# Will this change to a Trainium2 kernel pass its check?

The kernel runs 3 model parts in a row (loftr, citri, dsdec) on the 8 cores of one Trainium2 chip. It is written with Tile and Bass and kept as a source tree under src/, which a build step joins into one file. The check builds it, runs it in the instruction-level simulator with the race detector on, and compares the outputs with a reference. The source before the change passes.

## The change

~~~diff
--- a/src/citri/pool.py
+++ b/src/citri/pool.py
@@ -4,7 +4,7 @@
 from src.common.sync import wait
 from src.common.vectors import add_bias, of
 MEAN, SQUEEZE, EXCITE, ROWS = 0, 1, 3, (0, 3)
-def run(k, s):
+def run(k, s, piece):
     nc, v = k.nc, k.nc.vector
     ps = k.bank16(SQUEEZE)[:, 0:128]
     wait(v, s.pe(nc.tensor.transpose(ps, k["land_hsum"][:, :], k["ident"][:, :])))
@@ -20,10 +20,12 @@
     m = s.dve(v.scalar_tensor_tensor(k["mean16"][:, :], k["mean"][:, :], 1.0 / 1024, of(k, "citri_b_down0", 0, CHUNKS),
                                      ALU.mult, ALU.add))
     sq, ex = k.bank(SQUEEZE)[:, 0:1], k.bank(EXCITE)[:, 0:CHUNKS]
+    piece()
     wait(nc.tensor, m)
     m = chain(k, sq, [(k["w_sq"][:, c, :], k["mean16"][:, c:c + 1]) for c in range(CHUNKS)])
     wait(nc.scalar, s.pe(m))
     m = s.act(nc.scalar.activation(k["squeezed"][:, :], sq.to_broadcast([128, 128]), ACT.Relu, bias=of(k, "citri_b_sq0")))
+    piece()
     wait(nc.tensor, m)
     for c in range(CHUNKS):
         m = nc.tensor.matmul(ex[:, c:c + 1], k["w_ex"][:, 128 * c:128 * c + 128], k["squeezed"][:, 0:1], start=True, stop=True)
@@ -31,6 +33,7 @@
     m = s.dve(v.tensor_tensor(k["gate"][:, :], ex, of(k, "citri_b_ex0", 0, CHUNKS), ALU.add))
     wait(nc.scalar, m)
     m = s.act(nc.scalar.activation(k["gate"][:, :], k["gate"][:, :], ACT.Sigmoid))
+    piece()
     wait(v, m)
     return last, s.dve(v.tensor_tensor(k["gls"][:, :], k["gate"][:, :], of(k, "citri_ls0", 0, CHUNKS), ALU.mult))
 def rows(k, s):
--- a/src/dsdec/run.py
+++ b/src/dsdec/run.py
@@ -10,16 +10,14 @@
         cache.pieces(k, s, numbers, engines)
         warm.spin(k, spins, bank=cache.SPIN)
 def beside_states(k):
-    lists = cache.touched(range(4))
-    with Section(k, "cache_a", pe=lists["pe"] + " vec_rows2 b5", act=lists["act"], dve=lists["dve"] + " vecs2 b5") as s:
-        cache.pieces(k, s, range(4))
-        s.early(vectors.turn(k, s, vectors.SECOND, "vec_rows2", "vecs2", 5), "vecs2")
-        warm.spin(k, 9, bank=cache.SPIN)
+    with Section(k, "beside_states", pe="vec_rows2 ident ones b4 b5", dve="vecs2 b5") as s:
+        vectors.turn(k, s, vectors.SECOND, "vec_rows2", "vecs2", 5)
+        warm.spin(k, 8, bank=cache.SPIN)
 def turn_behind_norm(k):
-    with Section(k, "cache_b", pe="lat3 lat4 ident ones b3 b5 b6 b7", act="latT b7", dve="latT b5 b6") as s:
-        for i, engine, bank in ((7, "dve", 6), (8, "act", 7), (9, "dve", 5)):
+    with Section(k, "cache_b", pe="lat1 lat2 lat3 ident ones b3 b4 b5 b6 b7", act="latT b4 b7", dve="latT b5 b6") as s:
+        for i, engine, bank in ((3, "dve", 6), (4, "act", 7), (5, "dve", 5), (6, "act", 4)):
             cache.piece(k, s, i, engine, (), bank)
-        warm.spin(k, 3, bank=3)
+        warm.spin(k, 1, bank=3)
 def turn_uk(k):
     with Section(k, "dsdec_uk", pe="w_uk ident b6 b7", act="ukT b7", dve="ukT b6") as s:
         cache.keys_up(k, s)
@@ -29,13 +27,17 @@
 def query(k):
     with Section(k, "dsdec_query",
                  pe="ones land_hsum parts w_sq mean16 squeezed w_ex sqT ident hT1 w_qd0 w_qd1 w_kv qn ukT qnT qr "
-                    "b0 b1 b3 b4 b5 b6 b7",
-                 act="vecs2 squeezed gate xdT sqT qnT msg_q b1 b5 b6",
-                 dve="parts mean vecs2 mean16 gate gls y48 x48 xdT hT1 small qn kvs turns qc qs qr msg_q b0 b1 b3 b4 b7",
+                    "lat3 lat4 b0 b1 b2 b3 b4 b5 b6 b7",
+                 act="vecs2 squeezed gate xdT sqT qnT msg_q latT b1 b5 b6",
+                 dve="parts mean vecs2 mean16 gate gls y48 x48 xdT hT1 small qn kvs turns qc qs qr msg_q latT b0 b1 b3 b4 b5 b7",
                  pool="small half") as s:
-        last, gate = pool.run(k, s)
+        spare = iter(((7, "dve", 4), (8, "dve", 5), (9, "act", 6)))
+        def piece():
+            i, engine, bank = next(spare)
+            cache.piece(k, s, i, engine, (), bank)
+        last, gate = pool.run(k, s, piece)
         s.early(last, "w_down0 w_down1 w_down2 w_down3")
-        warm.spin(k, 6, bank=5)
+        warm.spin(k, 3, bank=2)
         absorb.run(k, s, *project.run(k, s, finish.kept(k, s, gate)))
 def wait_for_queries(k):
     lists = cache.touched(BESIDE_QUERIES)
--- a/src/loftr/keys.py
+++ b/src/loftr/keys.py
@@ -3,52 +3,61 @@
 from src.common.sync import wait
 from src.common.vectors import add_bias
 from src.loftr.config import CHUNKS, HEAD, ROWS, TAIL
-TILES = {"a": (0, ROWS), "b": (ROWS, TAIL)}
 BANKS = {"ka": 2, "kb": 3, "va": 4, "vb": 5}
+STATE = (0, 1, 6, 7)
+def groups(k, what):
+    return [(k.bank(BANKS[what])[TAIL * c:TAIL * c + TAIL, 0:128], slice(128 * c, 128 * c + 128)) for c in range(CHUNKS)]
 def project(k, s, what, ready):
-    first, rows = TILES[what[1]]
-    out, weight = k.bank(BANKS[what])[0:rows, :], k["w_" + what[0]]
+    weight = k["w_" + what[0]]
     wait(k.nc.tensor, *ready)
-    return s.pe(chain(k, out, [(k["hT"][:, c, first:first + rows], weight[:, c, :]) for c in range(CHUNKS)], start=False))
+    if what[1] == "a":
+        return s.pe(chain(k, k.bank(BANKS[what]), [(k["hT"][:, c, 0:ROWS], weight[:, c, :]) for c in range(CHUNKS)], start=False))
+    for c in range(CHUNKS):
+        for out, cols in groups(k, what):
+            m = k.nc.tensor.matmul(out, k["hT"][:, c, ROWS:ROWS + TAIL], weight[:, c, cols], start=False, stop=c == CHUNKS - 1)
+    return s.pe(m)
 def biases(k):
     for what, bank in BANKS.items():
-        rows = TILES[what[1]][1]
-        add_bias(k, k.bank(bank)[0:rows, :], "loftr_b_" + what[0], rows=rows)
+        if what[1] == "a":
+            add_bias(k, k.bank(bank), "loftr_b_" + what[0])
+        else:
+            for out, cols in groups(k, what):
+                add_bias(k, out, "loftr_b_" + what[0], rows=TAIL, cols=cols)
 def run(k, s, ready):
-    nc = k.nc
+    nc, v = k.nc, k.nc.vector
     done = {what: project(k, s, what, ready if what == "ka" else ()) for what in BANKS}
+    z = {"a": k.bank(BANKS["ka"]), "b": k.bank(BANKS["kb"])[:, 0:128]}
     low, expd, key = {}, {}, {}
-    for t, (_, rows) in TILES.items():
-        wait(nc.vector, done["k" + t])
-        low[t] = s.dve(nc.vector.tensor_scalar(k["km" + t][0:rows, :], k.bank(BANKS["k" + t])[0:rows, :], 0.0, None, ALU.min))
+    for t in "ab":
+        wait(v, done["k" + t])
+        low[t] = s.dve(v.tensor_scalar(k["km" + t][:, :], z[t], 0.0, None, ALU.min))
         wait(nc.scalar, low[t])
-        expd[t] = s.act(nc.scalar.activation(k["ke" + t][0:rows, :], k["km" + t][0:rows, :], ACT.Exp))
-    for t, (_, rows) in TILES.items():
-        wait(nc.vector, expd[t])
-        key[t] = s.dve(nc.vector.scalar_tensor_tensor(k["k" + t][0:rows, :], k.bank(BANKS["k" + t])[0:rows, :], 1.0,
-                                                      k["ke" + t][0:rows, :], ALU.add, ALU.max))
+        expd[t] = s.act(nc.scalar.activation(k["ke" + t][:, :], k["km" + t][:, :], ACT.Exp))
+    for t in "ab":
+        wait(v, expd[t])
+        key[t] = s.dve(v.scalar_tensor_tensor(k["k" + t][:, :], z[t], 1.0, k["ke" + t][:, :], ALU.add, ALU.max))
     wait(nc.scalar, done["va"])
     va = s.act(nc.scalar.copy(k["vxa"][:, :, 0:HEAD], k.bank(BANKS["va"]).rearrange("p (h e) -> p h e", e=HEAD)))
-    wait(nc.vector, done["vb"])
-    vb = s.dve(nc.vector.tensor_copy(k["vxb"][0:TAIL, :, 0:HEAD], k.bank(BANKS["vb"])[0:TAIL, :].rearrange("p (h e) -> p h e", e=HEAD)))
+    wait(v, done["vb"])
+    vb = s.dve(v.tensor_copy(k["vxb"][:, :, 0:HEAD], k.bank(BANKS["vb"])[:, 0:128].rearrange("p (h e) -> p h e", e=HEAD)))
     state(k, s, (key["a"], va), (key["b"], vb))
 def state(k, s, ready_a, ready_b):
-    nc = k.nc
-    out = [k.bank(b)[:, 0:260].rearrange("p (c n) -> p c n", c=2) for b in (0, 1)]
-    for t, ready in (("a", ready_a), ("b", ready_b)):
-        rows = TILES[t][1]
-        wait(nc.tensor, *ready)
-        for i in range(CHUNKS):
-            m = nc.tensor.matmul(out[i // 2][:, i % 2, :], k["k" + t][0:rows, 128 * i:128 * i + 128],
-                                 k["vx" + t][0:rows, 2 * i:2 * i + 2, :], start=t == "a" and i % 2 == 0,
-                                 stop=t == "b", skip_group_check=True)
-            if t == "b" and i % 2:
-                wait(nc.scalar if i == 3 else nc.vector, s.pe(m))
+    nc, out = k.nc, [k.bank(b)[:, 0:2 * (HEAD + 1)] for b in STATE]
+    wait(nc.tensor, *ready_a)
+    for i in range(CHUNKS):
+        nc.tensor.matmul(out[i], k["ka"][:, 128 * i:128 * i + 128], k["vxa"][:, 2 * i:2 * i + 2, :], start=True, stop=False)
+    wait(nc.tensor, *ready_b)
+    for i in range(CHUNKS):
+        rows = slice(TAIL * i, TAIL * i + TAIL)
+        m = nc.tensor.matmul(out[i], k["kb"][rows, :], k["vxb"][rows, :, :], start=False, stop=True)
+    m = s.pe(m)
     part = k["part"][:, :].rearrange("p (c n) -> p c n", c=CHUNKS)
-    for half in range(2):
+    wait(nc.vector, m)
+    wait(nc.scalar, m)
+    for i in (0, 2, 1, 3):
         for lo, cols in ((0, slice(0, 65)), (64, slice(65, 130))):
-            to, source = part[lo:lo + 64, 2 * half:2 * half + 2, :], out[half][lo:lo + 64, :, cols]
-            if half:
+            to, source = part[lo:lo + 64, i, :], out[i][lo:lo + 64, cols]
+            if i > 1:
                 s.act(nc.scalar.copy(to, source))
             else:
                 s.dve(nc.vector.tensor_copy(to, source))
--- a/src/loftr/norm_in.py
+++ b/src/loftr/norm_in.py
@@ -8,11 +8,12 @@
     a = norms.centre(k, s, outa, xa, k["stat_a"], root_a)
     b = norms.centre(k, s, outb, xb, k["stat_b"][0:SIDE], root_b)
     return a, b
-def turned(k, s, a, b, out, gain, bias, banks, ready_a, ready_b):
+def turned(k, s, a, b, out, gain, bias, banks, ready_a, ready_b, between=lambda: None):
     nc, marks = k.nc, []
     views = [k.bank16(bank)[:, 0:2 * TOKENS].rearrange("p (c t) -> p c t", c=2) for bank in banks]
     wait(nc.tensor, ready_a)
     turn.blocks(k, lambda c: views[c // 2][:, c % 2, 0:ROWS], a, range(4))
+    between()
     wait(nc.tensor, ready_b)
     for half, engine in enumerate((nc.vector, nc.scalar)):
         wait(engine, s.pe(turn.blocks(k, lambda c: views[half][:, c % 2, ROWS:TOKENS], b, (2 * half, 2 * half + 1), slice(0, SIDE))))
@@ -20,8 +21,8 @@
         affine = turn.affine_act if c > 1 else turn.affine_dve
         marks.append(affine(k, s, out[:, c, :], views[c // 2][:, c % 2, :], of(k, gain, c), of(k, bias, c)))
     return marks[1], marks[3]
-def first(k, s, a, b, *vectors):
+def first(k, s, a, b, vectors, between):
     for engine in (k.nc.scalar, k.nc.vector):
-        wait(engine, *vectors)
-    return turned(k, s, k["xna"], k["xnb"], k["hT"], "loftr_g_a", "loftr_b_a", (0, 1), a, b)
+        wait(engine, vectors)
+    return turned(k, s, k["xna"], k["xnb"], k["hT"], "loftr_g_a", "loftr_b_a", (0, 1), a, b, between)
 
--- a/src/loftr/plan.py
+++ b/src/loftr/plan.py
@@ -14,16 +14,16 @@
         Slot("land_state", (128, 8, LAND), BF16, w, 7392, "load", "state"),
         Slot("sx", (128, CHUNKS, 130), BF16, w, 11552, "load", "mix"),
         Slot("vxa", (128, HEADS, 65), BF16, w, 13600, "load", "keys"),
-        Slot("vxb", (128, HEADS, 65), BF16, w, 14656, "load", "keys"),
+        Slot("vxb", (128, 2, 65), BF16, w, 14656, "load", "keys"),
         Slot("ka", (128, 512), BF16, w, 15712, "keys", "keys"),
-        Slot("kb", (128, 512), BF16, w, 16736, "keys", "keys"),
+        Slot("kb", (128, 128), BF16, w, 16736, "keys", "keys"),
         Slot("mixT", (128, CHUNKS, TOKENS), BF16, w, 17760, "mix", "attn_out"),
         Slot("x2a", (128, 512), F32, w, 19136, "attn_out", "mlp"),
         Slot("x2b", (128, 512), F32, w, 21184, "attn_out", "mlp"),
         Slot("kma", (128, 512), F32, w, 23232, "keys", "keys"),
         Slot("kea", (128, 512), BF16, w, 25280, "keys", "keys"),
-        Slot("kmb", (128, 512), F32, w, 26304, "keys", "keys"),
-        Slot("keb", (128, 512), BF16, w, 28352, "keys", "keys"),
+        Slot("kmb", (128, 128), F32, w, 26304, "keys", "keys"),
+        Slot("keb", (128, 128), BF16, w, 28352, "keys", "keys"),
         Slot("qm", (128, CHUNKS, TOKENS), F32, w, 23232, "query", "query"),
         Slot("qe", (128, CHUNKS, TOKENS), BF16, w, 25984, "query", "query"),
         Slot("mixa", (128, 512), BF16, w, 23232, "mix", "mix"),
--- a/src/loftr/run.py
+++ b/src/loftr/run.py
@@ -8,26 +8,27 @@
 def front(k):
     with Section(k, "loftr_front",
                  pe="ones vec_rows tap_rows xna xnb hT ident pick bias w_k w_v ka kb vxa vxb b0 b1 b2 b3 b4 b5 b6 b7",
-                 act="primed half hT vecs kma kea kmb keb vxa part b1 b4",
-                 dve="xa xb stats statsb stat_a stat_b xna xnb vecs hT kma kmb kea keb ka kb vxb part b0 b2 b3 b5 b7",
+                 act="primed half hT vecs kma kea kmb keb vxa b1 b4 b6 b7",
+                 dve="xa xb stats statsb stat_a stat_b xna xnb vecs hT kma kmb kea keb ka kb vxb b0 b1 b2 b3 b5 b7",
                  pool="stat_a stat_b half") as s:
         warm.prime(k, s, ACT.Exp)
         warm.spin(k, 13, bank=6)
         normed = norm_in.normed(k, s, k["xa"][:, :], k["xb"][0:SIDE, :], k["xna"][:, :], k["xnb"][0:SIDE, :])
         early = vectors.turn(k, s, vectors.FIRST, "vec_rows", "vecs", 7)
+        warm.spin(k, 3, bank=6)
+        ready = norm_in.first(k, s, *normed, early, lambda: warm.spin(k, 2, bank=6))
         keys.biases(k)
         warm.spin(k, 3, bank=6)
-        ready = norm_in.first(k, s, *normed, early)
-        warm.spin(k, 2, bank=6)
-        s.early(vectors.turn(k, s, vectors.TAPS, "tap_rows", "taps", 7, early), "taps")
-        warm.spin(k, 2, bank=6)
         keys.run(k, s, ready)
+        s.early(("act", s.count["act"]), "part")
+        s.early(("dve", s.count["dve"]), "part")
+        s.early(vectors.turn(k, s, vectors.TAPS, "tap_rows", "taps", 5), "taps")
 def queries(k):
     with Section(k, "loftr_query", pe="hT w_q b2 b3", act="qm qe", dve="vecs b_q1 qm qe qT b2 b3") as s:
         query.run(k, s)
 def middle(k):
     with Section(k, "loftr_middle",
-                 pe="land_state ident sx qT mixa mixb mixT xa xb pick bias1 x2na x2nb h2T hidT xT_lo xT_hi un lat2 lat3 ones "
+                 pe="land_state ident sx qT mixa mixb mixT xa xb pick bias1 x2na x2nb h2T hidT xT_lo xT_hi un lat0 lat1 ones "
                     "b0 b1 b2 b3 b4 b5 b6 b7",
                  act="primed half sx mixT x2a x2b h2T hidT xT_hi edges cstat un hTc vecs2 latT b0 b1 b2 b3 b4 b5",
                  dve="sx inv mixa mixb mixT stats statsb stat_a stat_b x2na x2nb h2T x2a x2b ident taps diag_a xT_lo edges "
@@ -39,8 +40,10 @@
         def piece(*numbers, bank=None):
             for i in numbers:
                 pieces.append(cache.piece(k, s, i, "act", pieces[-1] if pieces else (), bank))
-        mixed = mix.run(k, s, state_in, lambda *read: (attn_out.start(k, *state_in, *read), piece(4), warm.spin(k, 2, bank=6)))
-        h2, x2 = attn_out.run(k, s, mixed, lambda: (warm.spin(k, 3, bank=6), piece(5), warm.spin(k, 3, bank=6)))
+        warm.spin(k, 4, bank=6)
+        mixed = mix.run(k, s, state_in, lambda *read: (attn_out.start(k, *state_in, *read), piece(0), warm.spin(k, 2, bank=6)))
+        h2, x2 = attn_out.run(k, s, mixed, lambda: (warm.spin(k, 3, bank=6), piece(1), warm.spin(k, 3, bank=6)))
+        warm.spin(k, 4, bank=6)
         hidden = mlp.up(k, s, h2)
         diag = taps.by_dve(k, s, 0)
         mlp.biases(k, x2)
@@ -58,7 +61,7 @@
         last = conv.convolve(k, s, 3)
         s.early(last, "diag_b")
         warm.spin(k, 3, bank=4)
-        piece(6, bank=2)
+        piece(2, bank=2)
         warm.spin(k, 3, bank=4)
         normed = conv.normed(k, s, first, last)
         s.early(normed[0], "b6 b7")
--- a/src/schedule.py
+++ b/src/schedule.py
@@ -47,15 +47,14 @@
 def first_layers(k):
     loads(k)
     loftr.front(k)
-    taps.by_pool(k, 2)
     gather(k, 0, k["land_state"][:, :, :], k["part"][:, :])
-    taps.by_pool(k, 3)
+    for c in (2, 3, 1):
+        taps.by_pool(k, c)
     k.stream.pause("land_state")
     lat = dsdec_load.cache(k)
-    k.stream.run("stream_loftr2", [lat[2], *loftr_load.weights(k, "w_mup", "w_mdown"), lat[3], lat[4]])
-    k.stream.run("stream_citri", citri_load.weights(k))
+    k.stream.run("stream_loftr2", loftr_load.weights(k, "w_mup", "w_mdown") + lat[2:4])
+    k.stream.run("stream_citri", citri_load.weights(k) + lat[4:5])
     loftr.queries(k)
-    taps.by_pool(k, 1)
     dsdec.beside_states(k)
     loftr.middle(k)
     dsdec.turn_behind_norm(k)
~~~

## Review

The change rewrites the key tail layout, cache turns and section lists. How do Section, wait, early and count work in src/common/sync.py?

~~~text
$ cat -n src/common/sync.py | sed -n '1,36p'
1	ENGINES = ("pe", "act", "dve", "pool")
2	def lines(tc):
3	    return {e: tc.alloc_semaphore(f"line_{e}") for e in ENGINES}
4	class Section:
5	    def __init__(self, k, name, **uses):
6	        self.k, self.uses, self.done = k, uses, {}
7	        self.count = dict.fromkeys(ENGINES, 0)
8	        self.guard = k.tc.tile_critical(name=name, done=self.done)
9	    def __enter__(self):
10	        self.guard.__enter__()
11	        return self
12	    def __exit__(self, *error):
13	        if error[0] is None:
14	            for e, names in self.uses.items():
15	                assert self.count[e], f"{e} has no mark"
16	                self.early((self.k.lines[e], self.count[e]), names)
17	            assert all(e in self.uses for e in ENGINES if self.count[e]), "an engine's tensors are not listed"
18	        return self.guard.__exit__(*error)
19	    def early(self, mark, names):
20	        mark = (self.k.lines.get(mark[0], mark[0]), mark[1]) if isinstance(mark[0], str) else mark
21	        self.done.setdefault(mark, []).extend(self.k[n][:] for n in names.split())
22	    def _mark(self, engine, inst):
23	        self.count[engine] += 1
24	        inst.then_inc(self.k.lines[engine], 1)
25	        return self.k.lines[engine], self.count[engine]
26	    def pe(self, inst):
27	        return self._mark("pe", inst)
28	    def act(self, inst):
29	        return self._mark("act", inst)
30	    def dve(self, inst):
31	        return self._mark("dve", inst)
32	    def pool(self, inst):
33	        return self._mark("pool", inst)
34	def wait(engine, *marks):
35	    for sem, count in marks:
36	        engine.wait_ge(sem, count)
~~~

src/common/sync.py lines 14 to 21 publish per-engine marks for listed tensors. In which order does src/schedule.py run sections, loads and taps, and what phase order does it set?

~~~text
$ cat -n src/schedule.py | sed -n '1,80p'
1	from src import outputs
2	from src.citri import load as citri_load
3	from src.citri import plan as citri_plan
4	from src.citri import run as citri
5	from src.citri import taps
6	from src.common import consts, vectors
7	from src.common.exchange import follow, gather, open_links, rows_from_first, scatter
8	from src.common.stream import Stream
9	from src.dsdec import load as dsdec_load
10	from src.dsdec import plan as dsdec_plan
11	from src.dsdec import run as dsdec
12	from src.loftr import load as loftr_load
13	from src.loftr import plan as loftr_plan
14	from src.loftr import run as loftr
15	ORDER = ["load", "norm_in", "keys", "cache", "query", "taps", "state", "mix", "attn_out", "mlp", "handover", "conv", "uk", "uk_out",
16	         "up", "down", "pool", "kept", "project", "absorb", "own_gate", "fresh", "scores", "context", "citri_out", "y1_out",
17	         "mix_d", "merge", "ffn_up", "ffn_down", "end"]
18	def slots():
19	    return consts.slots() + vectors.slots() + loftr_plan.slots() + citri_plan.slots() + dsdec_plan.slots()
20	def loads(k):
21	    nc, table = k.nc, consts.tables(k.nc)
22	    consts.load_cast(k, table)
23	    k.rank = nc.partition_id()
24	    own, side = loftr_load.rows(k)
25	    k.stream.group("rows_own", nc.sync, own)
26	    k.stream.group("rows_side", nc.scalar, side)
27	    k.stream.group("vectors_early", nc.sync, vectors.rows(k, "vec_rows", vectors.EARLY))
28	    k.stream.group("bias_early", nc.scalar, vectors.bias_rows(k, "bias"))
29	    k.stream.group("taps", nc.scalar, vectors.taps(k))
30	    k.stream.run("stream_loftr", loftr_load.weights(k, "w_k", "w_v", "w_q", "w_o") + dsdec_load.cache(k)[0:2])
31	    k.stream.group("vectors_late", nc.sync, vectors.rows(k, "vec_rows2", vectors.LATE)
32	                   + vectors.bias_rows(k, "bias1", "bias2"))
33	    k.stream.group("tables", nc.sync, consts.rest(k, table) + dsdec_load.constants(k))
34	    loftr_load.fills(k)
35	def run(k):
36	    with k.tc.manual_schedule():
37	        k.stream = Stream(k)
38	        outputs.landings(k)
39	        landings = [k[n][:] for n in ("land_state", "land_hsum", "x48", "land_kept", "y48")] + [k.rows0, k.tail0]
40	        with open_links(k, landings, 6) as k.links:
41	            first_layers(k)
42	        landings = [k[n][:] for n in ("land_q", "land_k", "land_c", "land_m", "land_x", "land_h", "land_y")]
43	        with open_links(k, landings + [k.rows1], 8) as k.links:
44	            last_layer(k)
45	def flat(k, name):
46	    return k[name][:, :, :].rearrange("p c t -> p (c t)")
47	def first_layers(k):
48	    loads(k)
49	    loftr.front(k)
50	    taps.by_pool(k, 2)
51	    gather(k, 0, k["land_state"][:, :, :], k["part"][:, :])
52	    taps.by_pool(k, 3)
53	    k.stream.pause("land_state")
54	    lat = dsdec_load.cache(k)
55	    k.stream.run("stream_loftr2", [lat[2], *loftr_load.weights(k, "w_mup", "w_mdown"), lat[3], lat[4]])
56	    k.stream.run("stream_citri", citri_load.weights(k))
57	    loftr.queries(k)
58	    taps.by_pool(k, 1)
59	    dsdec.beside_states(k)
60	    loftr.middle(k)
61	    dsdec.turn_behind_norm(k)
62	    rows_from_first(k, 2, flat(k, "x48"), flat(k, "x48s"))
63	    outputs.send_y0(k, 4)
64	    for odd in range(2):
65	        k.nc.scalar.dma_start(out=k["y0p"][64 * odd:64 * odd + 64, :], in_=k["y0a"][odd::2, :])
66	    k.stream.run("stream_query", dsdec_load.early(k))
67	    citri.hidden(k)
68	    gather(k, 1, k["land_hsum"][:, :], k["msg_hsum"][:, :], "R p f -> S (R p) f")
69	    dsdec.fill(k, "hT1", "sqT", "q32", "p32")
70	    scatter(k, 3, k["land_kept"][:, :, :], k["y48s"][:, :, :])
71	    gather(k, 5, k["y48"][:, :, :], k["land_kept"][:, 0, :], last=True)
72	    k.stream.pause("y48")
73	    k.stream.run("stream_gate", dsdec_load.cache(k)[5:6] + dsdec_load.rotations(k) + citri_load.scale(k) + dsdec_load.middle(k))
74	def last_layer(k):
75	    dsdec.turn_uk(k)
76	    dsdec.query(k)
77	    dsdec.fill(k, "xs", "mixTd", "hidTd")
78	    scatter(k, 0, k["land_q"][:, :, :], k["msg_q"][:, :, :])
79	    scatter(k, 1, k["land_k"][:, :, :], k["kvs"][:, :], "R (S j) f -> S j R f")
80	    dsdec.wait_for_queries(k)
~~~

src/schedule.py lines 47 to 61 place beside_states between loftr.queries and loftr.middle, and line 30 loads cache items 0 and 1 with the first weights. Which latent tile, which numbers and which banks does src/dsdec/cache.py use in piece, pieces and touched?

~~~text
$ cat -n src/dsdec/cache.py | sed -n '1,48p'
1	from src.common import warm
2	from src.common.sync import wait
3	from src.dsdec.config import LATC, OWN_HEADS, PASTC, SEQS
4	BANK, SPIN = {"dve": 6, "act": 7}, 4
5	PIECES = [(b, c) for b in range(SEQS) for c in range(0, LATC, 2)] + [(0, LATC), (2, LATC)]
6	def piece(k, s, i, engine, last=(), bank=None):
7	    nc, (b, c) = k.nc, PIECES[i]
8	    count = min(2, SEQS // 2 - b) if c == LATC else 2
9	    ps = k.bank16(bank or BANK[engine]).rearrange("p (x s e) -> p x s e", x=2, s=PASTC)[:, 0:count]
10	    wait(nc.tensor, *last)
11	    for x in range(count):
12	        for n in range(PASTC):
13	            source = k["rot"][:, b + x, n, :] if c == LATC else k[f"lat{b}"][:, n, 128 * (c + x):128 * (c + x) + 128]
14	            m = nc.tensor.transpose(ps[:, x, n, :], source, k["ident"][:, :])
15	    m = s.pe(m)
16	    out = k["rotT"][:, b:b + count, :] if c == LATC else k["latT"][:, b, c:c + 2, :]
17	    ps = ps.rearrange("p x s e -> p x (s e)")
18	    if engine == "act":
19	        wait(nc.scalar, m)
20	        return (s.act(nc.scalar.copy(out, ps)),)
21	    wait(nc.vector, m)
22	    return (s.dve(nc.vector.tensor_copy(out, ps)),)
23	def pieces(k, s, numbers, engines=("act", "dve"), spins=2):
24	    last = dict.fromkeys(engines, ())
25	    for n, i in enumerate(numbers):
26	        engine = engines[n % len(engines)]
27	        last[engine] = piece(k, s, i, engine, last[engine])
28	        warm.spin(k, spins, bank=SPIN)
29	    return last
30	def touched(numbers, engines=("act", "dve")):
31	    out = {"pe": {"ident", "ones", f"b{SPIN}"}}
32	    for n, i in enumerate(numbers):
33	        (b, c), engine = PIECES[i], engines[n % len(engines)]
34	        out["pe"] |= {"rot" if c == LATC else f"lat{b}", f"b{BANK[engine]}"}
35	        out.setdefault(engine, set()).update({"rotT" if c == LATC else "latT", f"b{BANK[engine]}"})
36	    return {engine: " ".join(sorted(names)) for engine, names in out.items()}
37	def keys_up(k, s, *ready):
38	    nc, marks = k.nc, []
39	    wait(nc.tensor, *ready)
40	    for h in range(OWN_HEADS):
41	        ps = k.bank16(BANK["act"] - h)[:, 0:512]
42	        for c in range(LATC):
43	            m = nc.tensor.transpose(ps[:, 128 * c:128 * c + 128], k["w_uk"][:, c, h, :], k["ident"][:, :])
44	        marks.append(s.pe(m))
45	    wait(nc.scalar, marks[1])
46	    s.act(nc.scalar.copy(k["ukT"][:, 0, :], k.bank16(BANK["act"])[:, 0:512]))
47	    wait(nc.vector, marks[1])
48	    s.dve(nc.vector.tensor_copy(k["ukT"][:, 1, :], k.bank16(BANK["act"] - 1)[:, 0:512]))
~~~

src/dsdec/cache.py lines 5 to 16 map piece numbers to lat tiles. What do the sections of src/dsdec/run.py list, and which numbers does BESIDE_QUERIES hold?

~~~text
$ cat -n src/dsdec/run.py | sed -n '1,62p'
1	from src.citri import finish, pool
2	from src.common import vectors, warm
3	from src.common.names import ACT
4	from src.common.sync import Section
5	from src.dsdec import absorb, cache, context, ffn, fresh, merge, project, scores
6	BESIDE_QUERIES = range(10, 14)
7	LATS = " ".join(f"lat{b}" for b in range(6))
8	def turn_cache(k, name, numbers, spins, engines=("act", "dve")):
9	    with Section(k, name, **cache.touched(numbers, engines)) as s:
10	        cache.pieces(k, s, numbers, engines)
11	        warm.spin(k, spins, bank=cache.SPIN)
12	def beside_states(k):
13	    lists = cache.touched(range(4))
14	    with Section(k, "cache_a", pe=lists["pe"] + " vec_rows2 b5", act=lists["act"], dve=lists["dve"] + " vecs2 b5") as s:
15	        cache.pieces(k, s, range(4))
16	        s.early(vectors.turn(k, s, vectors.SECOND, "vec_rows2", "vecs2", 5), "vecs2")
17	        warm.spin(k, 9, bank=cache.SPIN)
18	def turn_behind_norm(k):
19	    with Section(k, "cache_b", pe="lat3 lat4 ident ones b3 b5 b6 b7", act="latT b7", dve="latT b5 b6") as s:
20	        for i, engine, bank in ((7, "dve", 6), (8, "act", 7), (9, "dve", 5)):
21	            cache.piece(k, s, i, engine, (), bank)
22	        warm.spin(k, 3, bank=3)
23	def turn_uk(k):
24	    with Section(k, "dsdec_uk", pe="w_uk ident b6 b7", act="ukT b7", dve="ukT b6") as s:
25	        cache.keys_up(k, s)
26	def fill(k, *names):
27	    with Section(k, "fill_" + names[0], pool=" ".join(names)) as s:
28	        absorb.fill(k, s, *names)
29	def query(k):
30	    with Section(k, "dsdec_query",
31	                 pe="ones land_hsum parts w_sq mean16 squeezed w_ex sqT ident hT1 w_qd0 w_qd1 w_kv qn ukT qnT qr "
32	                    "b0 b1 b3 b4 b5 b6 b7",
33	                 act="vecs2 squeezed gate xdT sqT qnT msg_q b1 b5 b6",
34	                 dve="parts mean vecs2 mean16 gate gls y48 x48 xdT hT1 small qn kvs turns qc qs qr msg_q b0 b1 b3 b4 b7",
35	                 pool="small half") as s:
36	        last, gate = pool.run(k, s)
37	        s.early(last, "w_down0 w_down1 w_down2 w_down3")
38	        warm.spin(k, 6, bank=5)
39	        absorb.run(k, s, *project.run(k, s, finish.kept(k, s, gate)))
40	def wait_for_queries(k):
41	    lists = cache.touched(BESIDE_QUERIES)
42	    with Section(k, "dsdec_wait", pe=lists["pe"] + " pick bias2 squeezed w_ex xsel b0 b1 b3",
43	                 act=lists["act"] + " primed half b0 b3", dve=lists["dve"] + " xdT xsel xs yb ls yls sig y0p b1") as s:
44	        gate = pool.rows(k, s)
45	        s.early(gate, "sig")
46	        warm.prime(k, s, ACT.Exp)
47	        merge.residual(k, s)
48	        s.early(finish.own(k, s, gate), "y1")
49	        warm.spin(k, 2, bank=cache.SPIN)
50	        cache.pieces(k, s, BESIDE_QUERIES, spins=2)
51	def score(k):
52	    with Section(k, "dsdec_score", pe="ones q32 qd latT rotT new newT rotn rotnT ident b0 b1 b2 b3",
53	                 act="land_q land_k junk q32 qd p small b2", pool="small half",
54	                 dve="land_q land_k q32 small turns kc ks rotn g_c new newT rotnT dots owner spread b1 b2 b3") as s:
55	        ready = scores.operands(k, s)
56	        new = fresh.normed(k, s)
57	        dense = scores.dense(k, s)
58	        warm.spin(k, 2, bank=0)
59	        scores.past(k, s, 0, ready[0])
60	        turned = fresh.turned(k, s, *new)
61	        past = scores.past(k, s, 1, ready[1])
62	        scores.softmax(k, s, past, scores.new(k, s, dense, turned))
~~~

src/dsdec/run.py line 6 leaves numbers 10 to 13 for later, so the new numbers 0 to 9 are each turned once. One hazard is banks 4, 5 and 6 of the pieces in query against later users. Which banks does src/dsdec/absorb.py write, and which dve or act marks does the tensor engine wait for first?

~~~text
$ cat -n src/dsdec/absorb.py | sed -n '1,42p'
1	from src.common.sync import wait
2	from src.common.names import ALU
3	from src.dsdec.config import KV, LATC, NOPE, OWN_HEADS, PAD, PARTS, QUERY, ROT, SEQS, TOKENS
4	from src.dsdec.project import FRESH, OUT
5	from src.dsdec.rotate import rotate
6	TURNED, LATENT, ROTATED = 5, (6, 3), 4
7	def fill(k, s, *names):
8	    for name in names:
9	        s.pool(k.nc.gpsimd.memset(k[name][:, :, TOKENS:PAD] if name in ("hT1", "sqT") else k[name][:], 0.0))
10	def run(k, s, query, root, fresh):
11	    nc, v, a, factor = k.nc, k.nc.vector, k.nc.scalar, k["small"][:, 3:4]
12	    q = k.bank(OUT)[:, 0:QUERY]
13	    wait(v, query, root)
14	    m = s.dve(v.tensor_scalar(k["qn"][:, :], q[:, 0:NOPE], factor, None, ALU.mult))
15	    ps = k.bank16(TURNED)[:, 0:128]
16	    wait(nc.tensor, m)
17	    m = s.pe(nc.tensor.transpose(ps, k["qn"][:, :], k["ident"][:, :]))
18	    wait(a, m)
19	    m = s.act(a.copy(k["qnT"][:, :, :].rearrange("p h t -> p (h t)"), ps))
20	    wait(v, fresh)
21	    s.dve(v.tensor_scalar(k["kvs"][:, :], k.bank(FRESH)[0:TOKENS, 0:KV], k["small"][0:TOKENS, 3:4], None, ALU.mult))
22	    turned = rotate(k, s, q[:, NOPE:].rearrange("p (h e) -> p h e", e=32), 128, factor, k["qc"], k["qs"], k["qr"])
23	    wait(nc.tensor, m)
24	    msg = k["msg_q"][:, :, :].rearrange("p s (h c j) -> p s h c j", h=OWN_HEADS, c=PARTS)
25	    for h, bank in enumerate(LATENT):
26	        out = k.bank(bank)[:, 0:LATC * TOKENS].rearrange("p (c t) -> p c t", c=LATC)
27	        for c in range(LATC):
28	            m = nc.tensor.matmul(out[:, c, :], k["ukT"][:, h, 128 * c:128 * c + 128], k["qnT"][:, h, 0:TOKENS], start=True,
29	                                 stop=True)
30	        wait(a if h == 0 else v, s.pe(m))
31	        out = out.rearrange("p c (s j) -> p s c j", j=SEQS)
32	        if h == 0:
33	            s.act(a.copy(msg[:, :, h, 0:LATC, :], out))
34	        else:
35	            s.dve(v.tensor_copy(msg[:, :, h, 0:LATC, :], out))
36	    ps = k.bank16(ROTATED)[:, 0:128]
37	    wait(nc.tensor, turned)
38	    for copy in range(2):
39	        m = nc.tensor.transpose(ps[ROT * copy:ROT * copy + ROT], k["qr"][:, :, :].rearrange("p h e -> p (h e)"), k["ident"][:, :])
40	    wait(v, s.pe(m))
41	    ps = ps.rearrange("p (h t) -> p h t", h=OWN_HEADS)[:, :, 0:TOKENS].rearrange("p h (s j) -> p h s j", j=SEQS)
42	    s.dve(v.tensor_copy(msg[:, :, :, LATC, :].rearrange("p s h j -> p h s j"), ps))
~~~

Banks 5, 6 and 4 are reused in src/dsdec/absorb.py only after lines 16, 23 and 37 wait for dve or act marks later in program order than each piece, so that hazard closes. Other hazards are the partial-row groups in keys and the tap order. What do add_bias and turn do in src/common/vectors.py, with which start flags and banks?

~~~text
$ cat -n src/common/vectors.py | sed -n '1,60p'
1	from src.common.arena import Slot
2	from src.common.names import BF16, F32
3	from src.common.sync import wait
4	EARLY = {"loftr_g_a": 4, "loftr_b_a": 4, "loftr_b_q": 4}
5	LATE = {"loftr_g_m": 4, "loftr_b_m": 4, "loftr_b_mup": 8, "citri_g_a0": 8, "citri_b_a0": 8, "citri_b_up0": 16, "citri_b_down0": 8, "citri_b_sq0": 1, "citri_b_ex0": 8,
6	        "citri_ls0": 8, "dsdec_g_a": 16, "dsdec_g_m": 16, "spare": 1}
7	ROWS = EARLY | LATE
8	FIRST, SECOND = sum(EARLY.values()), sum(LATE.values())
9	TAPS = 11 * 8
10	BIAS = [("loftr_b_k", 0), ("loftr_b_v", 0), ("loftr_b_o", 0), ("loftr_b_mdown", 0), ("citri_b_down0", 0),
11	        ("citri_b_down0", 512), ("citri_b_ex0", 0), ("citri_b_ex0", 512)]
12	TABLES = {"bias": range(0, 2), "bias1": range(2, 4), "bias2": range(4, 8)}
13	def slots():
14	    c = "const"
15	    return [
16	        Slot("vec_rows", (128, 128), BF16, c, 2816, "load", "keys"),
17	        Slot("vec_rows2", (128, 128), BF16, c, 256, "load", "cache"),
18	        Slot("tap_rows", (128, 128), BF16, c, 3072, "load", "taps"),
19	        Slot("vecs", (128, FIRST), F32, c, 3328, "load", "end"),
20	        Slot("vecs2", (128, SECOND), F32, c, 3392, "load", "end"),
21	        Slot("taps", (128, TAPS), F32, c, 3840, "load", "mlp"),
22	        Slot("bias", (2, 512), BF16, c, 4256, "load", "keys"),
23	        Slot("bias1", (2, 512), BF16, "latt", 27648, "load", "mlp"),
24	        Slot("bias2", (4, 512), BF16, c, 1536, "load", "own_gate"),
25	    ]
26	def of(k, name, i=0, count=1):
27	    at = i
28	    for n, rows in ROWS.items():
29	        if n == name:
30	            break
31	        at += rows
32	    tile, at = ("vecs", at) if name in EARLY else ("vecs2", at - FIRST)
33	    return k[tile][:, at:at + count]
34	def add_bias(k, out, name, i=0, rows=128, cols=slice(0, 512)):
35	    r = BIAS.index((name, 512 * i))
36	    name, n = table(r), len(TABLES[table(r)])
37	    return k.nc.tensor.matmul(out, k["pick"][0:n, r - TABLES[name][0], 0:rows], k[name][:, cols], start=True, stop=False)
38	def table(r):
39	    return next(name for name, rows in TABLES.items() if r in rows)
40	def rows(k, slot, names):
41	    out, at = [], 0
42	    for name in names:
43	        source = k.ins["citri_b_sq0" if name == "spare" else name][:].rearrange("(r c) -> r c", c=128)
44	        out.append((slot, k[slot][at:at + ROWS[name], :], source))
45	        at += ROWS[name]
46	    return out
47	def bias_rows(k, *tables):
48	    out = []
49	    for name in tables:
50	        for at, r in enumerate(TABLES[name]):
51	            source = k.ins[BIAS[r][0]][BIAS[r][1]:BIAS[r][1] + 512]
52	            out.append((name, k[name][at:at + 1, :], source.rearrange("(r c) -> r c", r=1)))
53	    return out
54	def taps(k):
55	    return [("tap_rows", k["tap_rows"][0:TAPS, :], k.ins["citri_taps0"][:, :].rearrange("j (c e) -> (j c) e", e=128))]
56	def turn(k, s, rows, source, out, bank, *ready):
57	    nc, turned = k.nc, k.bank16(bank)
58	    wait(nc.tensor, *ready)
59	    wait(nc.vector, s.pe(nc.tensor.transpose(turned[:, 0:rows], k[source][0:rows, :], k["ident"][0:rows, 0:rows])))
60	    return s.dve(nc.vector.tensor_copy(k[out][:, :], turned[:, 0:rows]))
~~~

src/common/vectors.py line 37 starts each bias with start=True over the rows and columns given, so four starts now fall in one bank on different partitions. Where is TAIL set, and who fills vxb and vxa in src?

~~~text
$ grep -rnE 'TAIL|SIDE =|SIDE,|vxb|"vxa"|ROWS, |"kb"|"kmb"|"keb"|tile_position' src
src/citri/config.py:1:ROWS, HALO, TAPS = 128, 5, 11
src/citri/conv.py:1:from src.citri.config import EPS, ROWS, TAPS, chunk
src/common/consts.py:11:        Slot("pick", (ROWS, ROWS, 128), BF16, c, 512, FIRST, LAST),
src/common/consts.py:24:    pick = np.repeat(np.eye(ROWS, dtype=np.float32)[:, :, None], 128, axis=2)
src/loftr/mix.py:3:from src.loftr.config import CHUNKS, HEAD, ROWS, SIDE, TOKENS
src/loftr/mix.py:4:TILES = {"a": (0, ROWS, (0, 1)), "b": (ROWS, SIDE, (2, 3))}
src/loftr/mix.py:45:            m = nc.tensor.transpose(ps[:, c, ROWS:TOKENS], k["mixb"][0:SIDE, cols], k["ident"][0:SIDE, 0:SIDE])
src/loftr/handover.py:3:from src.loftr.config import HALO, ROWS, SIDE, TAIL
src/loftr/handover.py:7:    left, right = ROWS + TAIL, ROWS + TAIL + HALO
src/loftr/handover.py:13:        m = nc.tensor.transpose(ps[:, c, ROWS:ROWS + SIDE], k["y0b"][0:SIDE, cols], k["ident"][0:SIDE, 0:SIDE])
src/loftr/config.py:1:ROWS, TAIL, HALO = 128, 32, 5
src/loftr/config.py:2:SIDE = TAIL + 2 * HALO
src/loftr/norm_in.py:4:from src.loftr.config import EPS, ROWS, SIDE, TOKENS
src/loftr/norm_in.py:7:    root_b = norms.statistics(k, s, [xb], k["statsb"][0:SIDE], k["stat_b"][0:SIDE, :], EPS, [ready_b])
src/loftr/plan.py:16:        Slot("vxa", (128, HEADS, 65), BF16, w, 13600, "load", "keys"),
src/loftr/plan.py:17:        Slot("vxb", (128, HEADS, 65), BF16, w, 14656, "load", "keys"),
src/loftr/plan.py:19:        Slot("kb", (128, 512), BF16, w, 16736, "keys", "keys"),
src/loftr/plan.py:25:        Slot("kmb", (128, 512), F32, w, 26304, "keys", "keys"),
src/loftr/plan.py:26:        Slot("keb", (128, 512), BF16, w, 28352, "keys", "keys"),
src/loftr/run.py:10:                 pe="ones vec_rows tap_rows xna xnb hT ident pick bias w_k w_v ka kb vxa vxb b0 b1 b2 b3 b4 b5 b6 b7",
src/loftr/run.py:12:                 dve="xa xb stats statsb stat_a stat_b xna xnb vecs hT kma kmb kea keb ka kb vxb part b0 b2 b3 b5 b7",
src/loftr/run.py:16:        normed = norm_in.normed(k, s, k["xa"][:, :], k["xb"][0:SIDE, :], k["xna"][:, :], k["xnb"][0:SIDE, :])
src/loftr/attn_out.py:5:from src.loftr.config import CHUNKS, ROWS, SIDE
src/loftr/attn_out.py:6:TILES = {"a": (0, ROWS), "b": (ROWS, SIDE)}
src/loftr/attn_out.py:24:    a, b = norm_in.normed(k, s, k.bank(BANKS["a"]), k.bank(BANKS["b"])[0:SIDE, :], k["x2na"][:, :], k["x2nb"][0:SIDE, :],
src/loftr/load.py:3:from src.loftr.config import HALO, ROWS, TAIL
src/loftr/load.py:6:    side = [(0, TAIL, rank * TAIL + 1024), (TAIL, HALO, (rank * ROWS + 1024 - HALO) % 1024),
src/loftr/load.py:7:            (TAIL + HALO, HALO, rank * ROWS + ROWS)]
src/loftr/load.py:8:    return ([("xa", k["xa"][:, :], x[bass.ds(rank * ROWS, ROWS), :])],
src/loftr/load.py:15:    nc.gpsimd.memset(k["vxa"][:, :, 64:65], 1.0)
src/loftr/load.py:16:    nc.gpsimd.memset(k["vxb"][:, :, 64:65], 1.0)
src/loftr/keys.py:5:from src.loftr.config import CHUNKS, HEAD, ROWS, TAIL
src/loftr/keys.py:6:TILES = {"a": (0, ROWS), "b": (ROWS, TAIL)}
src/loftr/keys.py:7:BANKS = {"ka": 2, "kb": 3, "va": 4, "vb": 5}
src/loftr/keys.py:31:    va = s.act(nc.scalar.copy(k["vxa"][:, :, 0:HEAD], k.bank(BANKS["va"]).rearrange("p (h e) -> p h e", e=HEAD)))
src/loftr/keys.py:33:    vb = s.dve(nc.vector.tensor_copy(k["vxb"][0:TAIL, :, 0:HEAD], k.bank(BANKS["vb"])[0:TAIL, :].rearrange("p (h e) -> p h e", e=HEAD)))
src/dsdec/plan.py:3:from src.dsdec.config import (CHUNKS, HID, KV, LATC, OWN_HEADS, PAD, PART, PARTS, PASTC, QUERY, ROWS, SEQS, SLICE, TOKENS)
src/dsdec/plan.py:62:        Slot("dots", (ROWS, SEQS), F32, d, 23968, "scores", "scores"),
src/dsdec/plan.py:63:        Slot("spread", (ROWS, SEQS), BF16, d, 24000, "scores", "context"),
src/dsdec/plan.py:65:        Slot("p", (ROWS, 512), BF16, d, 24224, "scores", "context"),
(58 lines in all)
~~~

src/loftr/config.py line 1 sets TAIL to 32, so rows start at 0, 32, 64 and 96. Which rule in docs limits the start partition of a matmul operand or output to 0, 32, 64 or 96?

~~~text
$ grep -rnE 'tile_position|tile_size|row group|start partition|base partition|zero region|pending.zero|skip_group_check' docs
(library or docs, not printed)
~~~

The psum page counts clearing and groups per bank and 32-partition quadrant. By the tensor engine page, can row tiles finish out of order?

~~~text
$ cat -n docs/trainium-docs/engines/01-tensor-engine.md | sed -n '384,446p'
(library or docs, not printed)
~~~

The tensor page says matmuls end in order and row tiles need banks of their own, which STATE gives. Before the pool taps can be judged their placement must be seen: schedule line 50 moves from ahead of the gather to behind it, line 52 was behind it already, and line 58 moves up from behind loftr.queries to join them. What does src/citri/taps.py write in by_pool and by_dve?

~~~text
$ cat -n src/citri/taps.py | sed -n '1,19p'
1	from src.citri.config import HALF, TAPS
2	from src.common.names import ALU
3	from src.common.sync import Section
4	def diag(k, c):
5	    return k["diag_a" if c < 2 else "diag_b"][:, c % 2]
6	def by_pool(k, c):
7	    with Section(k, f"citri_taps{c}", pool="ident taps " + ("diag_a" if c < 2 else "diag_b")) as s:
8	        shape = [128, TAPS, 128]
9	        for h in range(2):
10	            taps = k["taps"][:, :].rearrange("p (j h c) -> p j h c", j=TAPS, h=2)[:, :, h, c:c + 1]
11	            s.pool(k.nc.gpsimd.tensor_tensor(diag(k, c)[:, :, 128 * h:128 * h + 128],
12	                                             k["ident"][:, :].unsqueeze(1).to_broadcast(shape), taps.to_broadcast(shape), ALU.mult))
13	def by_dve(k, s, c):
14	    for j in range(TAPS):
15	        for h in range(2):
16	            tap = 8 * j + HALF * h + c
17	            m = k.nc.vector.tensor_scalar(diag(k, c)[:, j, 128 * h:128 * h + 128], k["ident"][:, :], k["taps"][:, tap:tap + 1],
18	                                          None, ALU.mult)
19	    return s.dve(m)
~~~

src/citri/taps.py line 5 makes chunk 1 write diag_a, now ahead of loftr.queries. Which bytes and first phase does src/citri/plan.py give diag_a and diag_b?

~~~text
$ cat -n src/citri/plan.py | sed -n '1,42p'
1	from src.citri.config import CHUNKS, HALF, HIDDEN, KEPT, TAPS
2	from src.common.arena import Slot
3	from src.common.names import BF16, F32
4	def slots():
5	    w, c = "work", "const"
6	    halves = (128, HALF // 2, 138)
7	    out = [Slot(f"w_up{i}", (128, CHUNKS, 512), BF16, "cup", 8192 * i, "load", "up") for i in range(4)]
8	    out += [Slot(f"w_down{i}", (128, 4, 1024), BF16, "cdown", 8192 * i, "load", "pool") for i in range(4)]
9	    return out + [
10	        Slot("xT_lo", halves, BF16, w, 15712, "handover", "conv"),
11	        Slot("xT_hi", halves, BF16, w, 16288, "handover", "conv"),
12	        Slot("diag_a", (128, 2, TAPS, 256), BF16, "wa", 0, "taps", "conv"),
13	        Slot("diag_b", (128, 2, TAPS, 256), BF16, "diag", 0, "taps", "conv"),
14	        Slot("un", (128, CHUNKS, 128), BF16, w, 0, "conv", "conv"),
15	        Slot("cstats", (128, 12), F32, w, 23040, "conv", "conv"),
16	        Slot("cstat", (128, 3), F32, w, 23104, "conv", "conv"),
17	        Slot("hTc", (128, CHUNKS, 128), BF16, w, 2048, "conv", "up"),
18	        Slot("hidc", (128, HIDDEN, 128), BF16, w, 4096, "up", "down"),
19	        Slot("hsum", (128, HIDDEN), BF16, c, 2752, "up", "up"),
20	        Slot("hsum32", (128, HIDDEN), F32, c, 4192, "up", "up"),
21	        Slot("msg_hsum", (HIDDEN, 128), BF16, w, 24768, "up", "up"),
22	        Slot("land_hsum", (128, 128), BF16, c, 6432, "load", "pool"),
23	        Slot("parts", (128, 8, HIDDEN), BF16, w, 25024, "pool", "pool"),
24	        Slot("mean", (128, CHUNKS), F32, c, 2784, "pool", "pool"),
25	        Slot("yb", (128, 1024), BF16, w, 8192, "down", "citri_out"),
26	        Slot("y1", (128, 1024), BF16, w, 10240, "citri_out", "y1_out"),
27	        Slot("squeezed", (128, 128), BF16, w, 12288, "pool", "own_gate"),
28	        Slot("mean16", (128, CHUNKS), BF16, w, 12544, "pool", "pool"),
29	        Slot("y0p", (128, 512), BF16, w, 12576, "conv", "citri_out"),
30	        Slot("ls", (128, 1024), BF16, w, 16896, "down", "citri_out"),
31	        Slot("sig", (128, 1024), BF16, w, 18944, "own_gate", "citri_out"),
32	        Slot("yls", (128, 1024), BF16, w, 20992, "own_gate", "citri_out"),
33	        Slot("y48s", (128, CHUNKS, KEPT), BF16, w, 23552, "down", "down"),
34	        Slot("x48s", (128, HALF, KEPT), BF16, w, 24320, "handover", "conv"),
35	        Slot("x48", (128, HALF, KEPT), BF16, w, 29696, "load", "kept"),
36	        Slot("y48", (128, CHUNKS, KEPT), BF16, w, 30720, "load", "kept"),
37	        Slot("land_kept", (128, 8, KEPT), BF16, w, 31488, "load", "kept"),
38	        Slot("gate", (128, CHUNKS), F32, w, 24704, "pool", "kept"),
39	        Slot("gls", (128, CHUNKS), F32, w, 24736, "pool", "kept"),
40	        Slot("w_sq", (128, CHUNKS, 128), BF16, "gate", 0, "load", "pool"),
41	        Slot("w_ex", (128, 1024), BF16, "gate", 2048, "load", "own_gate"),
42	    ]
~~~

src/citri/plan.py line 12 puts diag_a at wa 0 with first phase taps, which schedule line 15 sets after query. Which weight of src/loftr/plan.py lies in wa from 0 on, and is it w_q that loftr.queries still reads after by_pool(1)?

~~~text
$ cat -n src/loftr/plan.py | sed -n '1,49p'
1	from src.common.arena import Slot
2	from src.common.names import BF16, F32
3	from src.loftr.config import CHUNKS, HEADS, HIDDEN, LAND, TOKENS
4	def slots():
5	    w = "work"
6	    return [
7	        Slot("xa", (128, 512), BF16, w, 0, "load", "attn_out"),
8	        Slot("xb", (128, 512), BF16, w, 1024, "load", "attn_out"),
9	        Slot("xna", (128, 512), BF16, w, 2048, "norm_in", "norm_in"),
10	        Slot("xnb", (128, 512), BF16, w, 3072, "norm_in", "norm_in"),
11	        Slot("hT", (128, CHUNKS, TOKENS), BF16, w, 4096, "norm_in", "query"),
12	        Slot("qT", (128, CHUNKS, TOKENS), BF16, w, 5472, "query", "mix"),
13	        Slot("part", (128, LAND), BF16, w, 6848, "keys", "state"),
14	        Slot("land_state", (128, 8, LAND), BF16, w, 7392, "load", "state"),
15	        Slot("sx", (128, CHUNKS, 130), BF16, w, 11552, "load", "mix"),
16	        Slot("vxa", (128, HEADS, 65), BF16, w, 13600, "load", "keys"),
17	        Slot("vxb", (128, HEADS, 65), BF16, w, 14656, "load", "keys"),
18	        Slot("ka", (128, 512), BF16, w, 15712, "keys", "keys"),
19	        Slot("kb", (128, 512), BF16, w, 16736, "keys", "keys"),
20	        Slot("mixT", (128, CHUNKS, TOKENS), BF16, w, 17760, "mix", "attn_out"),
21	        Slot("x2a", (128, 512), F32, w, 19136, "attn_out", "mlp"),
22	        Slot("x2b", (128, 512), F32, w, 21184, "attn_out", "mlp"),
23	        Slot("kma", (128, 512), F32, w, 23232, "keys", "keys"),
24	        Slot("kea", (128, 512), BF16, w, 25280, "keys", "keys"),
25	        Slot("kmb", (128, 512), F32, w, 26304, "keys", "keys"),
26	        Slot("keb", (128, 512), BF16, w, 28352, "keys", "keys"),
27	        Slot("qm", (128, CHUNKS, TOKENS), F32, w, 23232, "query", "query"),
28	        Slot("qe", (128, CHUNKS, TOKENS), BF16, w, 25984, "query", "query"),
29	        Slot("mixa", (128, 512), BF16, w, 23232, "mix", "mix"),
30	        Slot("mixb", (128, 512), BF16, w, 24256, "mix", "mix"),
31	        Slot("inv", (128, 2, HEADS), F32, w, 25280, "mix", "mix"),
32	        Slot("b_q1", (128, 4), F32, w, 29376, "load", "query"),
33	        Slot("stats", (128, 12), F32, w, 29440, "norm_in", "mlp"),
34	        Slot("stat_a", (128, 2), F32, w, 29504, "norm_in", "mlp"),
35	        Slot("stat_b", (128, 2), F32, w, 29536, "norm_in", "mlp"),
36	        Slot("statsb", (128, 12), F32, w, 29568, "norm_in", "mlp"),
37	        Slot("x2na", (128, 512), BF16, w, 2048, "attn_out", "attn_out"),
38	        Slot("x2nb", (128, 512), BF16, w, 3072, "attn_out", "attn_out"),
39	        Slot("h2T", (128, CHUNKS, TOKENS), BF16, w, 4096, "attn_out", "mlp"),
40	        Slot("hidT", (128, HIDDEN, TOKENS), BF16, w, 5472, "mlp", "mlp"),
41	        Slot("y0a", (128, 512), BF16, w, 13600, "mlp", "down"),
42	        Slot("y0b", (128, 512), BF16, w, 14656, "mlp", "down"),
43	        Slot("w_q", (128, 4, 512), BF16, "wa", 0, "load", "query"),
44	        Slot("w_k", (128, 4, 512), BF16, "wa", 4096, "load", "keys"),
45	        Slot("w_v", (128, 4, 512), BF16, "wa", 8192, "load", "keys"),
46	        Slot("w_o", (128, 4, 512), BF16, "wa", 12288, "load", "attn_out"),
47	        Slot("w_mup", (128, 4, 1024), BF16, "wa", 16384, "load", "mlp"),
48	        Slot("w_mdown", (128, 8, 512), BF16, "wa", 24576, "load", "mlp"),
49	    ]
~~~

w_q fills wa 0 to 4096 (4 x 512 x 2 bytes), while chunk 1 of diag_a starts at 11 x 256 x 2 = 5632 and ends at 11264, given TAPS 11, so by_pool(1) misses w_q. src/common/warm.py, src/loftr/mlp.py and src/loftr/state.py stay unread. Does the changed kernel pass the check?

## Verdict

1. The change splits the 32-row key tail over partition quadrants, moves the tap turn and pool taps, and spreads the latent turns.
2. Tail: TAIL is 32, so groups start at partitions 0, 32, 64 and 96, which the tensor page allows. Groups and start clearing count per bank and quadrant, so the four add_bias starts do not clear one another. Row tiles write separate STATE banks 0, 1, 6, 7; matmuls end in order, so one last mark suffices. The memset in load.py line 16 still fills column 64 of the new vxb.
3. Banks 0, 1 and 7 are free through ready, whose marks are those of the operations that read banks 0 and 1 and write hT, behind the vecs copy. Tap turn: bank 5 is free because ready_b contains the vb copy. The part marks follow its last copies.
4. by_pool(1) before queries weighs most: diag_a and w_q share wa. w_q ends at 4096; chunk 1 starts at 11*256*2 = 5632, over w_k and w_v, read in loftr_front; no cycle seen.
5. Query pieces use banks 4, 5, 6; absorb.py lines 16, 23, 37 wait for later marks of the copying engines. Lists name the lat tiles and banks; numbers 0 to 9 each occur once. lat3 and lat4 come in earlier streams.
6. Open, likely harmless: warm.py, mlp.py and state.py were not read.

Forecast: passes.

## The check

~~~text
tile_stack_loftr_citri_dsdec.py: 49 modules, 1758 lines
Relative error of output 0 in the simulator: 2.714e-03
Relative error of output 1 in the simulator: 3.326e-03
Relative error of output 2 in the simulator: 4.614e-03
1 passed
~~~

## What the pass rests on

The check passed with relative errors 2.714e-03, 3.326e-03 and 4.614e-03. The marks under which part is handed to gather are new, one for each copying engine. How do the changed lines of front stand in src/loftr/run.py, with their numbers?

~~~text
$ cat -n src/loftr/run.py | sed -n '8,30p'
8	def front(k):
9	    with Section(k, "loftr_front",
10	                 pe="ones vec_rows tap_rows xna xnb hT ident pick bias w_k w_v ka kb vxa vxb b0 b1 b2 b3 b4 b5 b6 b7",
11	                 act="primed half hT vecs kma kea kmb keb vxa b1 b4 b6 b7",
12	                 dve="xa xb stats statsb stat_a stat_b xna xnb vecs hT kma kmb kea keb ka kb vxb b0 b1 b2 b3 b5 b7",
13	                 pool="stat_a stat_b half") as s:
14	        warm.prime(k, s, ACT.Exp)
15	        warm.spin(k, 13, bank=6)
16	        normed = norm_in.normed(k, s, k["xa"][:, :], k["xb"][0:SIDE, :], k["xna"][:, :], k["xnb"][0:SIDE, :])
17	        early = vectors.turn(k, s, vectors.FIRST, "vec_rows", "vecs", 7)
18	        warm.spin(k, 3, bank=6)
19	        ready = norm_in.first(k, s, *normed, early, lambda: warm.spin(k, 2, bank=6))
20	        keys.biases(k)
21	        warm.spin(k, 3, bank=6)
22	        keys.run(k, s, ready)
23	        s.early(("act", s.count["act"]), "part")
24	        s.early(("dve", s.count["dve"]), "part")
25	        s.early(vectors.turn(k, s, vectors.TAPS, "tap_rows", "taps", 5), "taps")
26	def queries(k):
27	    with Section(k, "loftr_query", pe="hT w_q b2 b3", act="qm qe", dve="vecs b_q1 qm qe qT b2 b3") as s:
28	        query.run(k, s)
29	def middle(k):
30	    with Section(k, "loftr_middle",
~~~

The lines show part handed over under two marks, line 23 for the act copies and line 24 for the dve copies, since both exit lists no longer name part. Without line 24, does the broadcast in gather still start behind the dve copies of chunks 0 and 1?

Line 24 of src/loftr/run.py gives Tile the dve count at which part is written. In state of src/loftr/keys.py the vector engine copies chunks 0 and 1 into part and the scalar engine copies chunks 2 and 3, each waiting for the tensor engine but not for the other. Without line 24 part counts as finished at the act mark of line 23 alone. The broadcast in gather, which reads part, then has nothing that orders it behind the dve copies, so the race detector should report a data race between a vector copy and that send.

~~~diff
--- a/src/loftr/run.py
+++ b/src/loftr/run.py
@@ -21,7 +21,6 @@
         warm.spin(k, 3, bank=6)
         keys.run(k, s, ready)
         s.early(("act", s.count["act"]), "part")
-        s.early(("dve", s.count["dve"]), "part")
         s.early(vectors.turn(k, s, vectors.TAPS, "tap_rows", "taps", 5), "taps")
 def queries(k):
     with Section(k, "loftr_query", pe="hT w_q b2 b3", act="qm qe", dve="vecs b_q1 qm qe qT b2 b3") as s:
~~~

The build should succeed and the run likely stops with RaceCondition on part, between a tensor_copy of the vector engine in src/loftr/keys.py and the remote broadcast that reads part.

~~~text
tile_stack_loftr_citri_dsdec.py: 49 modules, 1757 lines
E   concourse.bass_interp.WorkerRaceCondition: Worker process crashed during simulation: 2 (exit code 1), 5 (exit code 1)
E   Worker 2 raised bass_rust.RaceCondition: Single-core race (core 1)
E   READ(timed_kernel/part_118) without proper synchronization with prior op WRITE(timed_kernel/part_118) which is DVE instruction #19, but this READ is only synchronized with DVE instructions through #18.
E   Prior Instruction I-496 : DVE TensorCopy wait:S[line_pe]>=8 out=[dt.bfloat16@timed_kernel/part_118_set:[[260, 64], [1, 65]]] in=[dt.float32@bank0_set:[[512, 64], [1, 65]]]  update:S[line_dve]++1 layer=timed_kernel
E   Current Instruction I-511 :  PL RemoteDMABroadcastHostgenTriggerAnt wait:S[monotonic_255]>=R[Pool_monotonic_255_cnt] out=[dt.bfloat16@timed_kernel/land_state_119_set:[[2080, 128], [1, 2080]]] in=[dt.bfloat16@timed_kernel/part_118_set:[[260, 128], [1, 260]]] contiguous_bytes=520 remote_sem=109 remote_sem_name=collective_0_88 local_sem_update=SyncUpdate(sync_type='semaphore', id=115, ant_name='collective_6_88', update_mode='sem-add-imm', update_value=16, update_reg=None) src_stride_d=0 src_stride_i=262144 src_stride_j=0 dst_stride_s=520 dst_stride_i=262144 dst_stride_j=0 dim_i=128 dim_j=1 dst_shared=False cce=0 cce_dtype=0 replica_group_size=8 port_peer_only=False  layer=timed_kernel
E   Prior WRITE AP: PhysicalAccessPattern(ap=[[260, 64], [1, 65]], offset=0, dtype=dt.bfloat16, dynamic_ap_info=None, memref='timed_kernel/part_118', memsetref='timed_kernel/part_118_set', shape_register=None, bass_ap=None)
E   Current READ AP: PhysicalAccessPattern(ap=[[260, 128], [1, 260]], offset=0, dtype=dt.bfloat16, dynamic_ap_info=None, memref='timed_kernel/part_118', memsetref='timed_kernel/part_118_set', shape_register=None, bass_ap=None)
E   Shadow view of prior WRITE:188
E   Shadow view of current READ:224
E   Prior Instruction Traceback:
E     File "test_sim_stack_loftr_citri_dsdec.py", line 1161, in test_tile_stack_loftr_citri_dsdec
E       _rtest()
E     File "test_sim_stack_loftr_citri_dsdec.py", line 867, in test_tile_stack_loftr_citri_dsdec
E       _ret = tile_stack_loftr_citri_dsdec_kernel(tc, ins, outs)
E     File "src/main.py:18, in tile_stack_loftr_citri_dsdec_kernel
E       schedule__run(common_kernel__Kernel(tc, ins, outs, schedule__slots(), schedule__ORDER))
E     File "src/schedule.py:41, in schedule__run
E       schedule__first_layers(k)
E     File "src/schedule.py:49, in schedule__first_layers
E       loftr_run__front(k)
E     File "src/loftr/run.py:22, in loftr_run__front
E       loftr_keys__run(k, s, ready)
E     File "src/loftr/keys.py:43, in loftr_keys__run
E       loftr_keys__state(k, s, (key["a"], va), (key["b"], vb))
E     File "src/loftr/keys.py:63, in loftr_keys__state
E       s.dve(nc.vector.tensor_copy(to, source))
E   Current Instruction Traceback:
E     File "test_sim_stack_loftr_citri_dsdec.py", line 1161, in test_tile_stack_loftr_citri_dsdec
E       _rtest()
E     File "test_sim_stack_loftr_citri_dsdec.py", line 867, in test_tile_stack_loftr_citri_dsdec
E       _ret = tile_stack_loftr_citri_dsdec_kernel(tc, ins, outs)
E     File "src/main.py:18, in tile_stack_loftr_citri_dsdec_kernel
E       schedule__run(common_kernel__Kernel(tc, ins, outs, schedule__slots(), schedule__ORDER))
E     File "src/schedule.py:41, in schedule__run
E       schedule__first_layers(k)
E     File "src/schedule.py:50, in schedule__first_layers
E       common_exchange__gather(k, 0, k["land_state"][:, :, :], k["part"][:, :])
E     File "src/common/exchange.py:15, in common_exchange__gather
E       common_exchange___broadcast(k, sem, out, mine, last, repeat=pattern)
E     File "src/common/exchange.py:10, in common_exchange___broadcast
...
E     File "concourse/bass.py", line 830, in remote_dma_broadcast_einops
E   caused by RuntimeError: in instruction I-511: OpDebugInfo(OpDebugInfoData { op_name: None, tensorizer_id: None, filename: Some("tile_stack_loftr_citri_dsdec.py"), lineno: Some(142), bass_funcname: Some("common_exchange___broadcast"), kernel_name: Some("test_tile_stack_loftr_citri_dsdec:timed_kernel"), 
E   (The other workers' errors are in this exception's `raised`, and on stderr.)
1 failed
~~~

## Why

In the version that passed, `src/loftr/run.py` lines 23 and 24 list `part` under an act mark and a dve mark; `state` in `src/loftr/keys.py` copies chunks 0 and 1 into it by the vector engine and chunks 2 and 3 by the scalar engine. With line 24 removed, the run failed with RaceCondition: on core 1 the broadcast in `gather` read `part` while synchronized with DVE instructions through #18, and the vector copy at offset 0 was #19. That run isolates the dve mark on `part`; no run isolates the quadrant layout of the key tail, the moved pool taps or the spread latent turns.

In these runs, `part`, written by two engines and sent by `gather`, passed when listed under a mark of each engine and raced when the dve mark was missing.

Read before the verdict: src/common/sync.py:1-36, src/schedule.py:1-80, src/dsdec/cache.py:1-48, src/dsdec/run.py:1-62, src/dsdec/absorb.py:1-42, src/common/vectors.py:1-60, docs/trainium-docs/engines/01-tensor-engine.md:384-446, src/citri/taps.py:1-19, src/citri/plan.py:1-42, src/loftr/plan.py:1-49.
